# Will this change to a Trainium2 kernel pass its check?

The kernel runs 4 model parts in a row (deberta, vae, musicgen, opt350) on the 8 cores of one Trainium2 chip. It is written with Tile and Bass and kept as a source tree under src/, which a build step joins into one file. The check builds it, runs it in the instruction-level simulator with the race detector on, and compares the outputs with a reference. The source before the change passes.

## The change

~~~diff
--- a/src/common/arena.py
+++ b/src/common/arena.py
@@ -2,7 +2,7 @@
 from concourse import mybir
 import concourse.bass as bass
 from src.common.kit import F32, P
-LIMIT = 206 * 1024
+LIMIT = 207 * 1024
 ALIGN = 64
 @dataclass
 class Buf:
@@ -18,23 +18,29 @@
         for d in self.shape:
             n *= d
         return -(-n // ALIGN) * ALIGN
-def plan(bufs, stages):
-    at = {s: i for i, s in enumerate(stages)}
-    placed = []
-    for b in sorted(bufs, key=lambda b: (-b.bytes() * b.copies, at[b.first])):
+def _first_fit(bufs, at):
+    placed, offsets = [], {}
+    for b in bufs:
         lo, hi, need = at[b.first], at[b.last], b.bytes() * b.copies
         assert lo <= hi, b.name
-        busy = sorted((o.offset, o.offset + o.bytes() * o.copies) for o in placed if at[o.first] <= hi and at[o.last] >= lo)
+        busy = sorted((offsets[o.name], offsets[o.name] + o.bytes() * o.copies) for o in placed if at[o.first] <= hi and at[o.last] >= lo)
         off = 0
         for s, e in busy:
             if off + need <= s:
                 break
             off = max(off, e)
-        b.offset = off
+        offsets[b.name] = off
         placed.append(b)
-    top = max(b.offset + b.bytes() * b.copies for b in placed)
+    return max(offsets[b.name] + b.bytes() * b.copies for b in bufs), offsets
+def plan(bufs, stages):
+    at = {s: i for i, s in enumerate(stages)}
+    size, span = (lambda b: b.bytes() * b.copies), (lambda b: at[b.last] - at[b.first])
+    keys = [lambda b: (-size(b), at[b.first]), lambda b: (-span(b), -size(b)), lambda b: -size(b) * (1 + span(b)), lambda b: (at[b.first], -size(b))]
+    top, offsets = min((_first_fit(sorted(bufs, key=k), at) for k in keys), key=lambda r: r[0])
     assert top <= LIMIT, f"SBUF plan needs {top} bytes of {LIMIT}"
-    return {b.name: b for b in placed}
+    for b in bufs:
+        b.offset = offsets[b.name]
+    return {b.name: b for b in bufs}
 class Arena:
     def __init__(self, tc, sb_pool, ps_pool, table):
         self.tc, self.sb_pool, self.ps_pool, self.table = tc, sb_pool, ps_pool, table
--- a/src/common/exchange.py
+++ b/src/common/exchange.py
@@ -7,6 +7,13 @@
     _broadcast(kit, dst, src, repeat=pattern)
 def scatter(kit, dst, src, pattern):
     _broadcast(kit, dst, src, rearrange=pattern)
+def gather_each(kit, parts):
+    with kit.tc.collective(replica_groups=GROUP, shared_outs=[d for d, _, _ in parts], sems=len(parts)) as cc:
+        incs = [
+            cc.remote_dma_broadcast_einops(dst, src, remote_sem=sem, repeat=pattern) for sem, (dst, src, pattern) in zip(cc.sems, parts)
+        ]
+        for sem, inc, (dst, _, _) in zip(cc.sems, incs, parts):
+            cc.wait_inc(sem, inc, acquire=[dst])
 def _broadcast(kit, dst, src, **how):
     with kit.tc.collective(replica_groups=GROUP, shared_outs=[dst], sems=1) as cc:
         (sem,) = cc.sems
--- a/src/common/norms.py
+++ b/src/common/norms.py
@@ -1,23 +1,29 @@
-from src.common.kit import ACT, ALU, BF16, P
-def columns(kit, v, vb, mean, rstd, out, gain, bias, eps, bank):
+from src.common import order
+from src.common.kit import ACT, ALU, P
+def columns(kit, v, vb, sq, mean, rstd, out, gain, bias, eps, banks):
     nc = kit.nc
     _, tiles, cols = v.shape
     size = tiles * P
-    nc.vector.tensor_copy(vb, v)
-    ps = kit.bank(bank, [P, cols], name="ln")
+    ps = kit.bank(banks[0], [P, cols], name="ln")
     for k in range(tiles):
+        nc.scalar.copy(vb[:, k, :], v[:, k, :])
         nc.tensor.matmul(ps[:], kit.ones[:], vb[:, k, :], start=k == 0, stop=k == tiles - 1)
     nc.vector.tensor_scalar_mul(mean, ps[:], 1.0 / size)
-    nc.vector.tensor_sub(v, v, mean.unsqueeze(1).to_broadcast([P, tiles, cols]))
-    nc.scalar.activation(vb, v, ACT.Square)
-    ps = kit.bank(bank, [P, cols], name="ln")
+    ps = kit.bank(banks[1], [P, cols], name="ln")
     for k in range(tiles):
-        nc.tensor.matmul(ps[:], kit.ones[:], vb[:, k, :], start=k == 0, stop=k == tiles - 1)
-    nc.scalar.activation(rstd, ps[:], ACT.Ln, bias=kit.eps[:, eps : eps + 1], scale=1.0 / size)
-    nc.scalar.activation(rstd, rstd, ACT.Exp, scale=-0.5)
+        nc.vector.tensor_sub(v[:, k, :], v[:, k, :], mean)
+        nc.scalar.activation(sq[:, k, :], v[:, k, :], ACT.Square)
+        nc.tensor.matmul(ps[:], kit.ones[:], sq[:, k, :], start=k == 0, stop=k == tiles - 1)
+    ln_exp(kit, rstd, ps[:], 1.0 / size, eps)
     for k in range(tiles):
         nc.vector.scalar_tensor_tensor(v[:, k, :], v[:, k, :], gain(k), rstd, ALU.mult, ALU.mult)
         nc.scalar.add(out[:, k, :], v[:, k, :], bias(k))
+def ln_exp(kit, out, x, scale, eps):
+    a = kit.nc.scalar
+    load = a.preload_act_table_set("natural_log_exp_and_others")
+    ln = a.activation(out, x, ACT.Ln, bias=kit.eps[:, eps : eps + 1], scale=scale)
+    order.behind(kit, ln, load, "table")
+    a.activation(out, out, ACT.Exp, scale=-0.5)
 def rows(kit, x, out, st, eps, minus_half):
     nc = kit.nc
     width = x.shape[1]
--- a/src/common/stream.py
+++ b/src/common/stream.py
@@ -12,7 +12,7 @@
     return Load(buf, lambda ins: [((slice(0, 1), slice(None)), ins[name][:].rearrange("(a c) -> a c", a=1))])
 class Stream:
     def __init__(self, kit, loads):
-        self.kit, self.todo = kit, list(loads)
+        self.kit, self.todo, self.last = kit, list(loads), None
     def issue(self, upto, gate=None):
         kit = self.kit
         keys = [l.key for l in self.todo]
@@ -22,6 +22,7 @@
             for at, src in load.parts(kit.ins):
                 dma = kit.nc.sync.dma_start(out=t[at], in_=src)
                 order.after(kit, dma, gate, "stream gate")
-                gate = None
+                order.behind(kit, dma, self.last, "stream order")
+                gate, self.last = None, dma
         self.todo = self.todo[n:]
 
--- a/src/deberta/attention.py
+++ b/src/deberta/attention.py
@@ -52,6 +52,9 @@
                 out, kit.state["d_V"][:, b, 64 * h : 64 * h + 64], self.turned[u % 2][:, b, :], start=b == 0, stop=b == KB - 1
             )
         ev.mark("pv", last)
+    def keep_warm(self, n):
+        for _ in range(n):
+            self.kit.nc.tensor.matmul(self.score[0][:, 0:512], self.kit.ones[:], self.kit.filler[:], start=True, stop=True)
     def divide(self, u):
         v, ev, st, prob = self.kit.nc.vector, self.ev, self.st[u % 4], self.prob[u % 3]
         ev.wait(v, "exp", u + 1)
@@ -94,6 +97,8 @@
             for f, u in ((self.divide, k - 2), (self.move_scores, k), (self.move_low, k - 2)):
                 at(u) and f(u)
             at(k - 3) and ends(k - 3) and self.put(k - 3)
+            if k == N + 2:
+                self.keep_warm(26)
             for f, u in ((self.exp, k - 1), (self.move_high, k - 2)):
                 at(u) and f(u)
     def tiles(self):
@@ -106,7 +111,7 @@
         }
 def run(kit):
     kit.state["d_send"] = kit.sb("d_send")
-    kit.nc.gpsimd.memset(kit.state["d_send"][64:128, :, 1, :], 0.0)
+    kit.nc.vector.memset(kit.state["d_send"][64:128, :, 1, :], 0.0)
     p, done = Pipeline(kit), {}
     with kit.tc.tile_critical(name="d_attention", done=done):
         p.run()
--- a/src/deberta/ffn.py
+++ b/src/deberta/ffn.py
@@ -3,10 +3,10 @@
 from src.common.matmul import accumulate
 from src.deberta.config import COLS, EPS, FT, KT
 from src.deberta.plan import VECS
-def layer_norm(kit, v, out, gain, bias, bank):
-    scratch = [kit.sb(n) for n in ("d_vb", "d_mean", "d_rstd")]
+def layer_norm(kit, v, out, gain, bias, banks):
+    scratch = [kit.sb(n) for n in ("d_vb", "d_sq", "d_mean", "d_rstd")]
     norms.columns(
-        kit, v[:], *(s[:] for s in scratch), out[:], lambda k: VECS.column(kit, gain, k), lambda k: VECS.column(kit, bias, k), EPS, bank
+        kit, v[:], *(s[:] for s in scratch), out[:], lambda k: VECS.column(kit, gain, k), lambda k: VECS.column(kit, bias, k), EPS, banks
     )
 def project(kit):
     nc = kit.nc
@@ -19,7 +19,7 @@
         pairs += [(wo[0:64, g, 1, 128 * f : 128 * f + 128], rhs[0:64, g, 1]) for g in range(4)]
         last = accumulate(nc, ps[:], pairs)
         nc.vector.scalar_tensor_tensor(v[:, f, :], ps[:], VECS.column(kit, "o", f), xoT[:, f, :], ALU.add, ALU.add)
-    layer_norm(kit, v, x1, "g_a", "b_a", 4)
+    layer_norm(kit, v, x1, "g_a", "b_a", (4, 5))
     kit.state["d_x1"] = x1
     return last
 def run(kit):
@@ -41,6 +41,6 @@
     v, yT = kit.sb("d_v"), kit.sb("d_yT")
     for f in range(KT):
         nc.vector.scalar_tensor_tensor(v[:, f, :], acc[f // 3][:, f % 3, :], VECS.column(kit, "down", f), x1[:, f, :], ALU.add, ALU.add)
-    layer_norm(kit, v, yT, "g_m", "b_m", 6)
+    layer_norm(kit, v, yT, "g_m", "b_m", (6, 7))
     kit.state["d_yT"] = yT
 
--- a/src/deberta/output.py
+++ b/src/deberta/output.py
@@ -1,4 +1,4 @@
-from src.common import exchange
+from src.common import exchange, order
 from src.common.kit import BF16
 from src.deberta.config import KT
 def rows(kit):
@@ -10,7 +10,8 @@
         ps = kit.bank(6, [128, 3, 128], BF16, "yT")
         for j in range(3):
             for hf in range(2):
-                nc.tensor.transpose(ps[64 * hf : 64 * hf + 64, j, :], cols[:, 3 * half + j, hf, 0:64], kit.ident[:])
+                t = nc.tensor.transpose(ps[64 * hf : 64 * hf + 64, j, :], cols[:, 3 * half + j, hf, 0:64], kit.ident[:])
+                order.behind(kit, t, kit.marks["v_mix"], "output late")
         nc.scalar.copy(y[:, at], ps[:].rearrange("p a b -> p (a b)"))
         ps = kit.bank(7, [128, 2, 3, 128], BF16, "ysT")
         for j in range(3):
--- a/src/deberta/plan.py
+++ b/src/deberta/plan.py
@@ -33,6 +33,7 @@
         Buf("d_down", (FT, D), BF16, "d_load", "d_ffn"),
         Buf("d_v", (KT, COLS), F32, "d_mix", "d_out"),
         Buf("d_vb", (KT, COLS), BF16, "d_mix", "d_out"),
+        Buf("d_sq", (KT, COLS), BF16, "d_mix", "d_out"),
         Buf("d_mean", (COLS,), F32, "d_mix", "d_out"),
         Buf("d_rstd", (COLS,), F32, "d_mix", "d_out"),
         Buf("d_x1", (KT, COLS), BF16, "d_mix", "d_out"),
--- a/src/musicgen/attention.py
+++ b/src/musicgen/attention.py
@@ -83,12 +83,12 @@
     accumulate(kit.nc, ps[:], ((hT[:, k, :], st["m_wv"][:, k, :]) for k in range(KT)))
     kit.nc.scalar.copy(v[:], ps[:])
     mixes = attend(kit, 0, qT, kT, v, st["m_mask"][:])
+    x = project(kit, 0, mixes, st["m_wo"], x, True)
     between[0]()
-    x = project(kit, 0, mixes, st["m_wo"], x, True)
     hT = norm_T(kit, 1, x, 1024, "g_c", "b_c")
     qT = kit.sb("m_qT")
     heads(kit, st["m_wcq"], hT, 2, qT, 0.125)
     mixes = attend(kit, 1, qT, st["m_ckT"], st["m_cv"], None)
+    st["m_x"] = project(kit, 1, mixes, st["m_wco"], x, False)
     between[1]()
-    st["m_x"] = project(kit, 1, mixes, st["m_wco"], x, False)
 
--- a/src/musicgen/load.py
+++ b/src/musicgen/load.py
@@ -1,3 +1,4 @@
+from src.common import order
 from src.common.consts import diagonal
 from src.common.kit import ALU, BF16
 from src.common.matmul import accumulate
@@ -19,7 +20,8 @@
     nc, mem = kit.nc, kit.state["m_mem"]
     ps = kit.bank(6, [128, MT, 128], BF16, "memT")
     for k in range(MT):
-        nc.tensor.transpose(ps[:, k, :], mem[:, 128 * k : 128 * k + 128], kit.ident[:])
+        t = nc.tensor.transpose(ps[:, k, :], mem[:, 128 * k : 128 * k + 128], kit.ident[:])
+        order.behind(kit, t, kit.marks["v_mix"], "memory late")
     memT = kit.sb("m_memT")
     nc.vector.tensor_copy(memT[:], ps[:])
     ckT, cv = kit.sb("m_ckT"), kit.sb("m_cv")
--- a/src/opt350/attention.py
+++ b/src/opt350/attention.py
@@ -55,8 +55,8 @@
 def layer_norm(kit, i, v, out, gain, bias):
     scratch = kit.sb("o_ln", copy=i)
     norms.columns(
-        kit, v[:], kit.sb("o_vb", copy=i)[:], scratch[:, 0, :], scratch[:, 1, :], out[:],
-        lambda k: VECS.column(kit, gain, k), lambda k: VECS.column(kit, bias, k), EPS, 7,
+        kit, v[:], kit.sb("o_vb", copy=i)[:], kit.sb("o_sq", copy=i)[:], scratch[:, 0, :], scratch[:, 1, :], out[:],
+        lambda k: VECS.column(kit, gain, k), lambda k: VECS.column(kit, bias, k), EPS, (6, 7),
     )
 def run(kit):
     nc, st = kit.nc, kit.state
--- a/src/opt350/load.py
+++ b/src/opt350/load.py
@@ -1,3 +1,4 @@
+from src.common import order
 from src.common.consts import diagonal
 from src.common.kit import BF16
 from src.common.stream import Load, row, tiles
@@ -27,6 +28,7 @@
     for i in range(3):
         ps = kit.bank(6 + i % 2, [128, 8, 128], BF16, "kT")
         for j in range(8):
-            nc.tensor.transpose(ps[:, j, :], K[:, 8 * i + j, :], kit.ident[:])
+            t = nc.tensor.transpose(ps[:, j, :], K[:, 8 * i + j, :], kit.ident[:])
+            order.behind(kit, t, kit.marks["m_mix0"], "keys late")
         (nc.scalar.copy if i % 2 else nc.vector.tensor_copy)(KTt[:, 8 * i : 8 * i + 8, 0:128], ps[:])
 
--- a/src/opt350/plan.py
+++ b/src/opt350/plan.py
@@ -28,6 +28,7 @@
         Buf("o_mixes", (8, B), BF16, "o_attn", "o_attn"),
         Buf("o_v", cols, F32, "o_attn", "end", copies=2),
         Buf("o_vb", cols, BF16, "o_attn", "end", copies=2),
+        Buf("o_sq", cols, BF16, "o_attn", "end", copies=2),
         Buf("o_ln", (2, B), F32, "o_attn", "end", copies=2),
         Buf("o_x1", cols, BF16, "o_attn", "end"),
         Buf("o_hf", (FT, B), F32, "o_attn", "end"),
--- a/src/vae/attention.py
+++ b/src/vae/attention.py
@@ -17,21 +17,23 @@
     sq = kit.state["v_bias"][:, 1, :]
     nc.vector.tensor_scalar_mul(sq, VECS.span(kit, "b_q", KT), SCALE)
     spread = lambda v: v.unsqueeze(2).to_broadcast([128, KT, 128])
-    kv, qT = kit.sb("v_kv"), kit.sb("v_qT")
-    out = {}
-    for i, w in enumerate(("v_wk", "v_wq")):
-        ps = kit.bank(2 + i, [128, KT, 128], name="qk")
+    kT, v, qT = kit.sb("v_kv", copy=0), kit.sb("v_kv", copy=1), kit.sb("v_qT")
+    split = lambda t: t[:].rearrange("p (k c) -> p k c", k=KT)
+    def features(w, bank):
+        ps = kit.bank(bank, [128, KT, 128], name="qk")
         for f in range(KT):
             accumulate(nc, ps[:, f, :], ((kit.state[w][:, k, 128 * f : 128 * f + 128], h[:, k, :]) for k in range(KT)))
-        out[w] = ps
+        return ps
+    ps = features("v_wk", 2)
+    nc.vector.tensor_add(split(kT), ps[:], spread(VECS.span(kit, "b_k", KT)))
     ps = kit.bank(4, [128, C], name="v")
     accumulate(nc, ps[:], ((h[:, k, :], kit.state["v_wv"][:, k, :]) for k in range(KT)))
-    nc.vector.tensor_add(kv[:, 0, :].rearrange("p (k c) -> p k c", k=KT), out["v_wk"][:], spread(VECS.span(kit, "b_k", KT)))
-    nc.scalar.copy(kv[:, 1, :], ps[:])
-    kvs = kit.sb("v_kvs")
-    exchange.gather(kit, kvs[:], kv[:], "R p i c -> S p R i c")
-    nc.vector.scalar_tensor_tensor(qT[:], out["v_wq"][:], SCALE, spread(sq), ALU.mult, ALU.add)
-    kit.state.update(v_qT=qT, v_kvs=kvs)
+    nc.scalar.copy(v[:], ps[:])
+    ks, vs = kit.sb("v_kvs", copy=0), kit.sb("v_kvs", copy=1)
+    exchange.gather_each(kit, [(ks[:], kT[:], "R p c -> S p R c"), (vs[:], v[:], "R p c -> S p R c")])
+    ps = features("v_wq", 3)
+    nc.vector.scalar_tensor_tensor(qT[:], ps[:], SCALE, spread(sq), ALU.mult, ALU.add)
+    kit.state.update(v_qT=qT, v_ks=ks, v_vs=vs)
 def turn_x2(kit):
     nc, x2 = kit.nc, kit.state["v_x2"]
     ps = kit.bank(5, [128, C], F32, "x2n")
@@ -40,10 +42,10 @@
     x2n = kit.state["v_x2n"] = kit.sb("v_x2n")
     nc.scalar.copy(x2n[:], ps[:])
 def attend(kit):
-    nc, qT, kvs = kit.nc, kit.state["v_qT"], kit.state["v_kvs"]
+    nc, qT, ks, vs = kit.nc, kit.state["v_qT"], kit.state["v_ks"], kit.state["v_vs"]
     s = kit.bank(0, [128, POS], name="s")
     for r in (0, 4):
-        last = accumulate(nc, s[:, 128 * r : 128 * r + 512], ((qT[:, f, :], kvs[:, r : r + 4, 0, 128 * f : 128 * f + 128]) for f in range(KT)))
+        last = accumulate(nc, s[:, 128 * r : 128 * r + 512], ((qT[:, f, :], ks[:, r : r + 4, 128 * f : 128 * f + 128]) for f in range(KT)))
     kit.mark("v_kvs", last)
     prob, st = kit.sb("v_P"), kit.sb("v_st")
     softmax.rows(kit, s[:], prob[:], st, nc.vector)
@@ -55,7 +57,8 @@
     nc.scalar.copy(PT[:, 4:8, :], ps[:, 4:8, :])
     o = kit.bank(3, [128, KT, 128], name="mix")
     for f in range(KT):
-        accumulate(nc, o[:, f, :], ((kvs[:, r, 1, 128 * f : 128 * f + 128], PT[:, r, :]) for r in range(8)))
+        last = accumulate(nc, o[:, f, :], ((vs[:, r, 128 * f : 128 * f + 128], PT[:, r, :]) for r in range(8)))
+    kit.mark("v_mix", last)
     mixT = kit.sb("v_mixT")
     nc.vector.tensor_add(mixT[:], o[:], VECS.span(kit, "b_v", KT).unsqueeze(2).to_broadcast([128, KT, 128]))
     ps = kit.bank(4, [128, C], name="wo")
--- a/src/vae/plan.py
+++ b/src/vae/plan.py
@@ -29,8 +29,8 @@
         Buf("v_h", (KT, 128), BF16, "v_qkv", "v_qkv"),
         Buf("v_bias", (4, KT), F32, "v_c1", "v_qkv"),
         Buf("v_qT", (KT, 128), BF16, "v_qkv", "v_attn"),
-        Buf("v_kv", (2, C), BF16, "v_qkv", "v_attn"),
-        Buf("v_kvs", (8, 2, C), BF16, "v_qkv", "v_attn"),
+        Buf("v_kv", (C,), BF16, "v_qkv", "v_attn", copies=2),
+        Buf("v_kvs", (8, C), BF16, "v_qkv", "v_attn", copies=2),
         Buf("v_P", (POS,), BF16, "v_attn", "v_attn"),
         Buf("v_PT", (8, 128), BF16, "v_attn", "v_attn"),
         Buf("v_st", (4,), F32, "v_attn", "v_attn"),
~~~

## Review

It adds a mark named v_mix and orders transposes behind it, and behind a mark m_mix0 that the diff does not set, through order.behind. Where in src/ are marks set, and where is each mark read?

~~~text
$ grep -rnE 'marks|\.mark\(|order\.(behind|after)|def (behind|after|mark)|last_on|filler|keep_warm|load\.|output\.' src
src/deberta/layer.py:3:    load.run(kit)
src/deberta/attention.py:36:        ev.mark("s", last)
src/deberta/attention.py:44:                ev.mark("t0" if b < SPLIT else "t1", last)
src/deberta/attention.py:54:        ev.mark("pv", last)
src/deberta/attention.py:58:        ev.mark("rc", v.reciprocal(st[:, 2:3], st[:, 1:2]))
src/deberta/attention.py:60:        ev.mark("nrm", v.tensor_scalar_mul(prob[:], prob[:], st[:, 2:3]))
src/deberta/attention.py:65:        ev.mark("cm", v.tensor_scalar(self.neg[u % 2][:], self.score[u % 2][:], -1.0, 3.0e38, ALU.mult, ALU.min, accum_out=low))
src/deberta/attention.py:69:        ev.mark("e0", v.tensor_copy(self.turned[u % 2][:, 0:SPLIT, :], self.t0))
src/deberta/attention.py:79:        ev.mark("oev", v.tensor_scalar_add(out, self.o[rows].rearrange("p (s c) -> p s c", c=n), bias[rows, :]))
src/deberta/attention.py:83:        ev.mark("exp", a.activation(self.prob[u % 3][:], self.neg[u % 2][:], ACT.Exp, bias=st[:, 0:1], scale=-1.0, accum_out=st[:, 1:2]))
src/deberta/attention.py:87:        ev.mark("e1", a.copy(self.turned[u % 2][:, SPLIT:, :], self.high[:]))
src/musicgen/attention.py:10:    kit.mark("m_in", nc.tensor.matmul(ps[:], kit.state["m_shift"][0:64, :], odd[0:64, 1, :], start=False, stop=True))
src/musicgen/attention.py:72:        kit.mark(f"m_mix{i}", accumulate(nc, ps[:], ((mixes[:, k, :], w[:, k, cols]) for k in range(KT))))
src/vae/conv.py:13:    kit.mark(f"v_gn{i}", first)
src/vae/attention.py:47:    kit.mark("v_kvs", last)
src/schedule.py:19:        loads = d_load.LOADS + v_load.LOADS + m_load.LOADS + o_load.LOADS
src/schedule.py:23:        kit.stream.issue("o_V", gate=kit.marks["v_kvs"])
src/schedule.py:25:        m_load.memory(kit)
src/schedule.py:26:        d_output.rows(kit)
src/schedule.py:33:    v_load.constants(kit)
src/schedule.py:34:    m_load.constants(kit)
src/schedule.py:35:    o_load.constants(kit)
src/schedule.py:37:    o_load.turn_keys(kit)
src/schedule.py:38:    kit.stream.issue("o_down", gate=kit.marks["m_in"])
src/schedule.py:39:    d_output.run(kit)
src/common/warm.py:7:            mm = kit.nc.tensor.matmul(ps[:], kit.ones[:], kit.filler[:], start=True, stop=True)
src/common/warm.py:8:            order.behind(kit, mm, last, "warm")
src/common/kit.py:18:        self._pid, self.marks = {}, {}
src/common/kit.py:23:    def mark(self, name, inst):
src/common/kit.py:24:        self.marks[name] = inst
src/common/stream.py:21:            t = kit.state[load.key] = kit.sb(load.buf)
src/common/stream.py:22:            for at, src in load.parts(kit.ins):
src/common/stream.py:24:                order.after(kit, dma, gate, "stream gate")
src/common/order.py:5:def after(kit, later, earlier, why="hand order"):
src/common/order.py:8:def behind(kit, later, earlier, why="hand order"):
src/common/consts.py:11:        Buf("c_filler", (512,), BF16, first, last),
src/common/consts.py:23:    kit.filler = kit.sb("c_filler")
src/common/consts.py:24:    nc.vector.memset(kit.filler[:], 1.0)
src/common/events.py:5:    def mark(self, kind, inst):
~~~

The marks are stored by kit.py:24, m_mix is set in project at musicgen/attention.py:72, v_kvs at vae/attention.py:47, and the memory, rows and turn_keys calls sit at schedule.py:25, 26 and 37. The order of stages around them is still open: does schedule.py set v_mix and m_mix0 before their readers run, and which stage holds which callback?

~~~text
$ cat -n src/schedule.py | sed -n '1,60p'
1	from src.common import arena, consts, stream
2	from src.deberta import config as d_config, layer as d_layer, load as d_load, output as d_output, plan as d_plan
3	from src.musicgen import config as m_config, layer as m_layer, load as m_load, plan as m_plan
4	from src.opt350 import attention as o_attention, config as o_config, ffn as o_ffn, load as o_load, plan as o_plan
5	from src.vae import config as v_config, layer as v_layer, load as v_load, plan as v_plan
6	STAGES = [
7	    "d_load", "d_qkv", "d_attn", "d_mix", "d_ffn", "d_out", "v_c1", "v_c2", "v_qkv", "v_attn", "v_out",
8	    "m_self", "m_cross", "m_ffn", "o_qkv", "o_attn", "end",
9	]
10	def shard_spec():
11	    return {**d_config.SHARDS, **v_config.SHARDS, **m_config.SHARDS, **o_config.SHARDS}
12	def run(kit):
13	    bufs = consts.bufs(STAGES[0], STAGES[-1]) + d_plan.bufs() + v_plan.bufs() + m_plan.bufs() + o_plan.bufs()
14	    table = arena.plan(bufs, STAGES)
15	    sb_pool, ps_pool = arena.pools(kit.tc)
16	    with sb_pool as sb, ps_pool as ps:
17	        kit.arena = arena.Arena(kit.tc, sb, ps, table)
18	        consts.build(kit)
19	        loads = d_load.LOADS + v_load.LOADS + m_load.LOADS + o_load.LOADS
20	        kit.stream = stream.Stream(kit, loads)
21	        d_layer.run(kit, lambda: constants(kit))
22	        v_layer.run(kit)
23	        kit.stream.issue("o_V", gate=kit.marks["v_kvs"])
24	        m_layer.hand_over(kit)
25	        m_load.memory(kit)
26	        d_output.rows(kit)
27	        m_layer.run(kit, [lambda: between_self_and_cross(kit), lambda: v_layer.store(kit)])
28	        o_attention.run(kit)
29	        o_ffn.run(kit)
30	def constants(kit):
31	    for vecs in (v_plan.VECS, m_plan.VECS, o_plan.VECS):
32	        vecs.load(kit, kit.nc.gpsimd, 7)
33	    v_load.constants(kit)
34	    m_load.constants(kit)
35	    o_load.constants(kit)
36	def between_self_and_cross(kit):
37	    o_load.turn_keys(kit)
38	    kit.stream.issue("o_down", gate=kit.marks["m_in"])
39	    d_output.run(kit)
~~~

schedule.py:22-27 runs vae before memory and rows, so v_mix exists when read if v_layer sets it, and turn_keys comes from between[0]. With the moved calls m_mix0 would be set first if project is its setter. Which banks and tiles do project, attend and norm_T use in musicgen attention?

~~~text
$ cat -n src/musicgen/attention.py | sed -n '1,80p'
1	from src.common import exchange, norms
2	from src.common.kit import ACT, ALU, AX, BF16
3	from src.common.matmul import accumulate
4	from src.musicgen.config import EPS, KT
5	from src.musicgen.plan import VECS
6	def rows_in(kit):
7	    nc, odd = kit.nc, kit.state["m_odd"]
8	    ps = kit.bank(0, [128, 512], name="x")
9	    nc.tensor.matmul(ps[:], kit.ident[0:64, :], odd[0:64, 0, :], start=True, stop=False)
10	    kit.mark("m_in", nc.tensor.matmul(ps[:], kit.state["m_shift"][0:64, :], odd[0:64, 1, :], start=False, stop=True))
11	    x = kit.sb("m_x")
12	    nc.vector.tensor_copy(x[:, 0:512], ps[:])
13	    return x
14	def norm_T(kit, i, x, width, gain, bias):
15	    nc = kit.nc
16	    n = kit.sb("m_n")
17	    norms.rows(kit, x[:, :width], n[:, :width], kit.sb("m_st", copy=i), EPS, kit.state["m_mhalf"][:])
18	    hT = kit.sb("m_hT")
19	    tiles = width // 128
20	    ps = kit.bank(1, [128, tiles, 128], BF16, "nT")
21	    for k in range(tiles):
22	        nc.tensor.transpose(ps[:, k, :], n[:, 128 * k : 128 * k + 128], kit.ident[:])
23	    for k in range(KT):
24	        g, b = VECS.column(kit, gain, k), VECS.column(kit, bias, k)
25	        if k % 2:
26	            nc.scalar.activation(hT[:, k, :], ps[:, k % tiles, :], ACT.Identity, bias=b, scale=g)
27	        else:
28	            nc.vector.tensor_scalar(hT[:, k, :], ps[:, k % tiles, :], g, b, ALU.mult, ALU.add)
29	    return hT
30	def heads(kit, w, hT, bank, out, scale=None):
31	    ps = kit.bank(bank, [128, 128], name="qk")
32	    accumulate(kit.nc, ps[:], ((w[:, k, :], hT[:, k, :]) for k in range(KT)))
33	    if scale is None:
34	        kit.nc.scalar.copy(out[:], ps[:])
35	    else:
36	        kit.nc.vector.tensor_scalar_mul(out[:], ps[:], scale)
37	def attend(kit, i, qT, kT, v, mask):
38	    nc = kit.nc
39	    s = kit.bank(4, [128, 2, 512], name="s")
40	    for h in range(2):
41	        r = slice(64 * h, 64 * h + 64)
42	        nc.tensor.matmul(s[:, h, 0:128], qT[r, :], kT[r, :], start=True, stop=True)
43	    st, prob = kit.sb("m_st", copy=2 + i), kit.sb("m_P")
44	    scores = s[:, :, 0:128]
45	    if mask is not None:
46	        masked = kit.sb("m_s")
47	        nc.vector.tensor_tensor(masked[:], scores, mask.unsqueeze(1).to_broadcast([128, 2, 128]), ALU.min)
48	        scores = masked[:]
49	    nc.vector.tensor_reduce(st[:, 0:2], scores, AX.X, ALU.max, negate=True)
50	    for h in range(2):
51	        nc.scalar.activation(prob[:, h, :], scores[:, h, :], ACT.Exp, bias=st[:, h : h + 1], accum_out=st[:, 2 + h : 3 + h])
52	    nc.vector.reciprocal(st[:, 4:6], st[:, 2:4])
53	    nc.vector.tensor_mul(prob[:], prob[:], st[:, 4:6].unsqueeze(2).to_broadcast([128, 2, 128]))
54	    ps = kit.bank(2, [128, 2, 128], BF16, "pT")
55	    for h in range(2):
56	        nc.tensor.transpose(ps[:, h, :], prob[:, h, :], kit.ident[:])
57	    PT = kit.sb("m_PT")
58	    nc.vector.tensor_copy(PT[:], ps[:])
59	    o = kit.bank(3, [128, 128], name="o")
60	    for h in range(2):
61	        nc.tensor.matmul(o[64 * h : 64 * h + 64, :], v[:, 64 * h : 64 * h + 64], PT[:, h, :], start=True, stop=True)
62	    mixT, mixes = kit.sb("m_mixT", copy=i), kit.sb("m_mixes", copy=i)
63	    nc.vector.tensor_copy(mixT[:], o[:])
64	    exchange.gather(kit, mixes[:], mixT[:], "R p c -> S p R c")
65	    return mixes
66	def project(kit, i, mixes, w, x, twice):
67	    nc = kit.nc
68	    out = kit.sb("m_x", copy=1 - i)
69	    for half in range(2):
70	        ps = kit.bank(6 + half, [128, 512], name="wo")
71	        cols = slice(512 * half, 512 * half + 512)
72	        kit.mark(f"m_mix{i}", accumulate(nc, ps[:], ((mixes[:, k, :], w[:, k, cols]) for k in range(KT))))
73	        nc.vector.tensor_add(out[:, cols], ps[:], x[:, 0:512] if twice else x[:, cols])
74	    return out
75	def run(kit, between):
76	    st = kit.state
77	    x = rows_in(kit)
78	    hT = norm_T(kit, 0, x, 512, "g_a", "b_a")
79	    qT, kT, v = kit.sb("m_qT"), kit.sb("m_kT"), kit.sb("m_v")
80	    heads(kit, st["m_wq"], hT, 2, qT, 0.125)
~~~

The schedule lines show d_output.rows at line 26 before the musicgen layer and d_output.run at line 39 inside the callback, while the diff changes a transpose in output.py. Which tiles, banks and engines do rows and run in output.py use, and which collective do they start?

~~~text
$ cat -n src/deberta/output.py | sed -n '1,60p'
1	from src.common import exchange
2	from src.common.kit import BF16
3	from src.deberta.config import KT
4	def rows(kit):
5	    nc, yT = kit.nc, kit.state["d_yT"]
6	    cols = yT[:].rearrange("p k (hf c) -> p k hf c", hf=2)
7	    y, small = kit.sb("d_yn"), kit.sb("d_ys")
8	    for half in range(2):
9	        at = slice(384 * half, 384 * half + 384)
10	        ps = kit.bank(6, [128, 3, 128], BF16, "yT")
11	        for j in range(3):
12	            for hf in range(2):
13	                nc.tensor.transpose(ps[64 * hf : 64 * hf + 64, j, :], cols[:, 3 * half + j, hf, 0:64], kit.ident[:])
14	        nc.scalar.copy(y[:, at], ps[:].rearrange("p a b -> p (a b)"))
15	        ps = kit.bank(7, [128, 2, 3, 128], BF16, "ysT")
16	        for j in range(3):
17	            for hf in range(2):
18	                nc.tensor.transpose(ps[0:16, hf, j, :], cols[:, 3 * half + j, hf, 64:80], kit.ident[:])
19	        nc.scalar.copy(small[0:16, :, at], ps[0:16].rearrange("p h a b -> p h (a b)"))
20	    kit.state.update(d_yn=y, d_ys=small)
21	def run(kit):
22	    nc, y, small, out = kit.nc, kit.state["d_yn"], kit.state["d_ys"], kit.outs[0]
23	    land, tiny = kit.sb("d_land"), kit.sb("d_tiny")
24	    def sends(r):
25	        return [(land[:, r, :], y[:]), (tiny[16 * r : 16 * r + 16], small[0:16])]
26	    exchange.to_root(kit, [land[:], tiny[:]], sends, "y0")
27	    def store():
28	        nc.sync.dma_start(out=out[256:384, :], in_=y[:])
29	        nc.sync.dma_start(out=out[384:1280, :].rearrange("(r p) c -> p r c", p=128), in_=land[:, 1:8, :])
30	        lines = out[0:256, :].rearrange("(b hf q) c -> b q hf c", b=2, hf=2)
31	        nc.sync.dma_start(out=lines[0, 0:16], in_=small[0:16])
32	        nc.sync.dma_start(out=lines[0, 16:64], in_=tiny[16:64])
33	        nc.sync.dma_start(out=lines[1], in_=tiny[64:128])
34	    exchange.at_root(kit, store)
~~~

attention.py:66-74 shows project in banks 6 and 7 and the m_mix0 mark at line 72; output.py:10 and 15 use banks 6 and 7 as well, and run sends y and small to the root. How does arena.py place a tile and a bank, now that offsets change with the new plan?

~~~text
$ cat -n src/common/arena.py | sed -n '1,80p'
1	from dataclasses import dataclass
2	from concourse import mybir
3	import concourse.bass as bass
4	from src.common.kit import F32, P
5	LIMIT = 206 * 1024
6	ALIGN = 64
7	@dataclass
8	class Buf:
9	    name: str
10	    shape: tuple
11	    dtype: object
12	    first: str
13	    last: str
14	    copies: int = 1
15	    offset: int = -1
16	    def bytes(self):
17	        n = mybir.dt.size(self.dtype)
18	        for d in self.shape:
19	            n *= d
20	        return -(-n // ALIGN) * ALIGN
21	def plan(bufs, stages):
22	    at = {s: i for i, s in enumerate(stages)}
23	    placed = []
24	    for b in sorted(bufs, key=lambda b: (-b.bytes() * b.copies, at[b.first])):
25	        lo, hi, need = at[b.first], at[b.last], b.bytes() * b.copies
26	        assert lo <= hi, b.name
27	        busy = sorted((o.offset, o.offset + o.bytes() * o.copies) for o in placed if at[o.first] <= hi and at[o.last] >= lo)
28	        off = 0
29	        for s, e in busy:
30	            if off + need <= s:
31	                break
32	            off = max(off, e)
33	        b.offset = off
34	        placed.append(b)
35	    top = max(b.offset + b.bytes() * b.copies for b in placed)
36	    assert top <= LIMIT, f"SBUF plan needs {top} bytes of {LIMIT}"
37	    return {b.name: b for b in placed}
38	class Arena:
39	    def __init__(self, tc, sb_pool, ps_pool, table):
40	        self.tc, self.sb_pool, self.ps_pool, self.table = tc, sb_pool, ps_pool, table
41	        self.count = 0
42	    def sb(self, name, copy=0, shape=None, dtype=None):
43	        b = self.table[name]
44	        assert copy < b.copies
45	        self.count += 1
46	        return self.sb_pool.tile(
47	            [P, *(shape or b.shape)], dtype or b.dtype, name=f"{name}_{self.count}", offset=b.offset + copy * b.bytes()
48	        )
49	    def bank(self, first, shape, dtype=F32, name="ps"):
50	        self.count += 1
51	        return self.ps_pool.tile(list(shape), dtype, name=f"{name}_{self.count}", offset=first * 2048)
52	def pools(tc):
53	    return (
54	        tc.tile_pool(name="sb", bufs=1),
55	        tc.tile_pool(name="ps", bufs=1, space=bass.MemoryType.PSUM),
56	    )
~~~

The diff splits the buffers v_kv and v_kvs, adds d_sq and o_sq and recomputes every offset. Which buffers exist in src/, with which shapes, stages and copies, so that the stage ranges can be compared with their readers?

~~~text
$ grep -rnE 'Buf\("' src
src/opt350/plan.py:10:        *(Buf("o_w" + n, (KT, 128), BF16, "v_attn", "o_qkv") for n in ("q", "k", "v")),
src/opt350/plan.py:11:        Buf("o_wo", (KT, D), BF16, "v_attn", "o_attn"),
src/opt350/plan.py:12:        Buf("o_up", (KT, FF), BF16, "v_attn", "end"),
src/opt350/plan.py:13:        Buf("o_down", (FT, D), BF16, "v_attn", "end"),
src/opt350/plan.py:14:        Buf("o_bv", (128,), BF16, "v_attn", "o_qkv"),
src/opt350/plan.py:15:        Buf("o_K", (B, 128), BF16, "v_attn", "m_cross"),
src/opt350/plan.py:16:        Buf("o_V", (B, 128), BF16, "v_attn", "o_attn"),
src/opt350/plan.py:17:        Buf("o_KT", (B, 129), BF16, "m_self", "o_attn"),
src/opt350/plan.py:18:        Buf("o_Q", (B, 64), BF16, "d_load", "o_attn"),
src/opt350/plan.py:19:        Buf("o_vs", (128,), BF16, "d_load", "o_attn"),
src/opt350/plan.py:20:        Buf("o_diag", (B, 2), BF16, "d_load", "o_attn"),
src/opt350/plan.py:21:        Buf("o_new", (B, 2), BF16, "o_attn", "o_attn"),
src/opt350/plan.py:22:        Buf("o_xT", cols, BF16, "o_qkv", "end"),
src/opt350/plan.py:23:        Buf("o_P", (129,), BF16, "o_attn", "o_attn"),
src/opt350/plan.py:24:        Buf("o_PT", (64,), BF16, "o_attn", "o_attn"),
src/opt350/plan.py:25:        Buf("o_st", (4,), F32, "o_attn", "o_attn"),
src/opt350/plan.py:26:        Buf("o_pn", (1,), F32, "o_attn", "o_attn"),
src/opt350/plan.py:27:        Buf("o_mixT", (B,), BF16, "o_attn", "o_attn"),
src/opt350/plan.py:28:        Buf("o_mixes", (8, B), BF16, "o_attn", "o_attn"),
src/opt350/plan.py:29:        Buf("o_v", cols, F32, "o_attn", "end", copies=2),
src/opt350/plan.py:30:        Buf("o_vb", cols, BF16, "o_attn", "end", copies=2),
src/opt350/plan.py:31:        Buf("o_ln", (2, B), F32, "o_attn", "end", copies=2),
src/opt350/plan.py:32:        Buf("o_x1", cols, BF16, "o_attn", "end"),
src/opt350/plan.py:33:        Buf("o_hf", (FT, B), F32, "o_attn", "end"),
src/opt350/plan.py:34:        Buf("o_hid", (FT, B), BF16, "o_attn", "end"),
src/opt350/plan.py:35:        Buf("o_part", cols, F32, "o_attn", "end"),
src/opt350/plan.py:36:        Buf("o_parts", (8, *cols), F32, "o_attn", "end"),
src/opt350/plan.py:37:        Buf("o_y3T", cols, BF16, "end", "end"),
src/opt350/plan.py:38:        Buf("o_y3", (D,), BF16, "end", "end"),
src/deberta/plan.py:14:        Buf("d_xn", (D,), BF16, "d_load", "d_qkv", copies=KB),
src/deberta/plan.py:15:        Buf("d_xT", (KT, S), BF16, "d_load", "d_qkv"),
src/deberta/plan.py:16:        Buf("d_wq", (KT, 256), BF16, "d_load", "d_qkv"),
src/deberta/plan.py:17:        Buf("d_wk", (KT, 256), BF16, "d_load", "d_qkv"),
src/deberta/plan.py:18:        Buf("d_wv", (KT, 192), BF16, "d_load", "d_qkv"),
src/deberta/plan.py:19:        Buf("d_T", (H, T_COLS), BF16, "d_load", "d_attn"),
src/deberta/plan.py:20:        Buf("d_xo", (2, D), BF16, "d_load", "d_attn"),
src/deberta/plan.py:21:        Buf("d_xoT", (KT, COLS), BF16, "d_load", "d_mix"),
src/deberta/plan.py:22:        Buf("d_QT", (2, 640), BF16, "d_qkv", "d_attn"),
src/deberta/plan.py:23:        Buf("d_KT", (2, S), BF16, "d_qkv", "d_attn"),
src/deberta/plan.py:24:        Buf("d_V", (KB, 192), BF16, "d_qkv", "d_attn"),
(129 lines in all)
~~~

arena.py:46-51 gives fixed offsets, and the list of buffers was cut at 40 lines before the musicgen and vae ones; what frees older tiles is not shown in arena.py. Do the stage ranges in deberta/plan.py of d_yT, d_yn, d_ys, d_land and d_tiny reach their readers in output.py after the callbacks move?

~~~text
$ cat -n src/deberta/plan.py | sed -n '10,60p'
10	    whole("up", "deberta_b_up", FT), whole("down", "deberta_b_down", KT), whole("g_m", "deberta_g_m", KT), whole("b_m", "deberta_b_m", KT),
11	])
12	def bufs():
13	    return VECS.bufs() + [
14	        Buf("d_xn", (D,), BF16, "d_load", "d_qkv", copies=KB),
15	        Buf("d_xT", (KT, S), BF16, "d_load", "d_qkv"),
16	        Buf("d_wq", (KT, 256), BF16, "d_load", "d_qkv"),
17	        Buf("d_wk", (KT, 256), BF16, "d_load", "d_qkv"),
18	        Buf("d_wv", (KT, 192), BF16, "d_load", "d_qkv"),
19	        Buf("d_T", (H, T_COLS), BF16, "d_load", "d_attn"),
20	        Buf("d_xo", (2, D), BF16, "d_load", "d_attn"),
21	        Buf("d_xoT", (KT, COLS), BF16, "d_load", "d_mix"),
22	        Buf("d_QT", (2, 640), BF16, "d_qkv", "d_attn"),
23	        Buf("d_KT", (2, S), BF16, "d_qkv", "d_attn"),
24	        Buf("d_V", (KB, 192), BF16, "d_qkv", "d_attn"),
25	        Buf("d_P", (S,), BF16, "d_attn", "d_attn", copies=3),
26	        Buf("d_neg", (S,), F32, "d_attn", "d_attn", copies=2),
27	        Buf("d_PT", (KB, 128), BF16, "d_attn", "d_attn", copies=2),
28	        Buf("d_st", (4,), F32, "d_attn", "d_attn", copies=4),
29	        Buf("d_send", (8, 2, 80), BF16, "d_attn", "d_mix"),
30	        Buf("d_recv", (8, 2, 80), BF16, "d_attn", "d_mix"),
31	        Buf("d_wo", (4, 2, D), BF16, "d_load", "d_mix"),
32	        Buf("d_up", (KT, FF), BF16, "d_load", "d_ffn"),
33	        Buf("d_down", (FT, D), BF16, "d_load", "d_ffn"),
34	        Buf("d_v", (KT, COLS), F32, "d_mix", "d_out"),
35	        Buf("d_vb", (KT, COLS), BF16, "d_mix", "d_out"),
36	        Buf("d_mean", (COLS,), F32, "d_mix", "d_out"),
37	        Buf("d_rstd", (COLS,), F32, "d_mix", "d_out"),
38	        Buf("d_x1", (KT, COLS), BF16, "d_mix", "d_out"),
39	        Buf("d_hid", (FT, COLS), BF16, "d_ffn", "d_ffn"),
40	        Buf("d_yT", (KT, COLS), BF16, "d_ffn", "v_out"),
41	        Buf("d_yn", (D,), BF16, "v_c1", "end"),
42	        Buf("d_ys", (2, D), BF16, "v_c1", "end"),
43	        Buf("d_land", (8, D), BF16, "v_c1", "end"),
44	        Buf("d_tiny", (2, D), BF16, "v_c1", "end"),
45	    ]
~~~

The moved calls in musicgen/attention.py place project before the callbacks that use d_land and before the store of the vae output. Which stage ranges do m_x, m_mixes, m_mem and the other musicgen buffers have?

~~~text
$ cat -n src/musicgen/plan.py | sed -n '8,60p'
8	        *(Buf("m_w" + n, (KT, 128), BF16, "d_ffn", "m_self") for n in ("q", "k", "v")),
9	        Buf("m_wo", (KT, D), BF16, "d_ffn", "m_self"),
10	        Buf("m_wcq", (KT, 128), BF16, "d_ffn", "m_cross"),
11	        Buf("m_wck", (MT, 128), BF16, "d_ffn", "m_cross"),
12	        Buf("m_wcv", (MT, 128), BF16, "d_ffn", "m_cross"),
13	        Buf("m_wco", (KT, D), BF16, "d_ffn", "m_cross"),
14	        Buf("m_up", (KT, 512), BF16, "d_ffn", "m_ffn"),
15	        Buf("m_down", (FT, D), BF16, "d_ffn", "m_ffn"),
16	        Buf("m_mem", (MEM,), BF16, "d_ffn", "m_self"),
17	        Buf("m_memT", (MT, 128), BF16, "v_c1", "m_self"),
18	        Buf("m_shift", (128,), BF16, "d_load", "m_self"),
19	        Buf("m_mask", (128,), F32, "d_load", "m_self"),
20	        Buf("m_odd", (8, 512), BF16, "v_out", "m_self"),
21	        Buf("m_x", (D,), F32, "m_self", "m_ffn", copies=2),
22	        Buf("m_n", (D,), BF16, "m_self", "m_ffn"),
23	        Buf("m_hT", (KT, 128), BF16, "m_self", "m_ffn"),
24	        Buf("m_st", (32,), F32, "m_self", "m_ffn", copies=4),
25	        Buf("m_mhalf", (1,), F32, "d_load", "m_ffn"),
26	        Buf("m_qT", (128,), BF16, "m_self", "m_cross"),
27	        Buf("m_kT", (128,), BF16, "m_self", "m_cross"),
28	        Buf("m_v", (128,), BF16, "m_self", "m_cross"),
29	        Buf("m_ckT", (128,), BF16, "m_self", "m_cross"),
30	        Buf("m_cv", (128,), BF16, "m_self", "m_cross"),
31	        Buf("m_s", (2, 128), F32, "m_self", "m_cross"),
32	        Buf("m_P", (2, 128), BF16, "m_self", "m_cross"),
33	        Buf("m_PT", (2, 128), BF16, "m_self", "m_cross"),
34	        Buf("m_mixT", (128,), BF16, "m_self", "m_cross", copies=2),
35	        Buf("m_mixes", (8, 128), BF16, "m_self", "m_cross", copies=2),
36	        Buf("m_hid", (FT, 128), BF16, "m_ffn", "m_ffn"),
37	        Buf("m_part", (8, 128), F32, "m_ffn", "m_ffn"),
38	        Buf("m_parts", (8, 128), F32, "m_ffn", "m_ffn"),
39	        Buf("m_sum", (128,), BF16, "m_ffn", "m_ffn"),
40	        Buf("m_y2", (8, 128), BF16, "m_ffn", "o_qkv"),
41	    ]
~~~

deberta/plan.py:40 ends d_yT at v_out; musicgen/plan.py:29-30 starts m_ckT and m_cv at m_self, yet schedule.py:25 runs memory before rows reads d_yT at line 26. New offsets may put them on one another. Other hazards: the SBUF top, LayerNorm banks, keep_warm on score[0], two-semaphore gather, table preload. Which vae buffers and sizes enter the plan?

~~~text
$ cat -n src/vae/plan.py | sed -n '1,60p'
1	from src.common.arena import Buf
2	from src.common.kit import BF16, F32
3	from src.common.vectors import Pack, whole
4	from src.vae.config import C, KT, POS
5	VECS = Pack("v_vecs", "d_load", "v_out", [whole(k, "vae_" + k, KT) for k in (
6	    "g_r1", "b_r1", "b_c1c", "time", "g_r2", "b_r2", "b_c2c", "g_at", "b_at", "b_q", "b_k", "b_v")])
7	def bufs():
8	    sq = (KT, C)
9	    return VECS.bufs() + [
10	        Buf("v_c1", (3, *sq), BF16, "d_attn", "v_c1"),
11	        Buf("v_c2", (3, *sq), BF16, "d_attn", "v_c2"),
12	        Buf("v_wq", sq, BF16, "d_attn", "v_qkv"),
13	        Buf("v_wk", sq, BF16, "d_attn", "v_qkv"),
14	        Buf("v_wv", sq, BF16, "d_attn", "v_qkv"),
15	        Buf("v_wo", sq, BF16, "d_attn", "v_out"),
16	        Buf("v_bo", (C,), BF16, "d_attn", "v_out"),
17	        Buf("v_mask", (18,), F32, "d_load", "v_c2"),
18	        Buf("v_group", (128,), F32, "d_load", "v_qkv"),
19	        Buf("v_mhalf", (KT,), F32, "d_load", "v_qkv"),
20	        Buf("v_xT", (KT, 128), BF16, "d_ffn", "v_qkv"),
21	        Buf("v_ex", (KT, 4), F32, "v_c1", "v_qkv", copies=3),
22	        Buf("v_all", (8, KT, 4), F32, "v_c1", "v_qkv", copies=3),
23	        Buf("v_gn", (136,), F32, "v_c1", "v_qkv", copies=3),
24	        Buf("v_stat", (KT, 6), F32, "v_c1", "v_qkv", copies=3),
25	        Buf("v_ends", (2, KT), F32, "v_c1", "v_c2"),
26	        Buf("v_wide", (KT, 130), BF16, "v_c1", "v_c2", copies=2),
27	        Buf("v_x2", (KT, 128), F32, "v_c2", "v_out"),
28	        Buf("v_x2n", (C,), F32, "v_c2", "v_out"),
29	        Buf("v_h", (KT, 128), BF16, "v_qkv", "v_qkv"),
30	        Buf("v_bias", (4, KT), F32, "v_c1", "v_qkv"),
31	        Buf("v_qT", (KT, 128), BF16, "v_qkv", "v_attn"),
32	        Buf("v_kv", (2, C), BF16, "v_qkv", "v_attn"),
33	        Buf("v_kvs", (8, 2, C), BF16, "v_qkv", "v_attn"),
34	        Buf("v_P", (POS,), BF16, "v_attn", "v_attn"),
35	        Buf("v_PT", (8, 128), BF16, "v_attn", "v_attn"),
36	        Buf("v_st", (4,), F32, "v_attn", "v_attn"),
37	        Buf("v_mixT", (KT, 128), BF16, "v_attn", "v_out"),
38	        Buf("v_y1", (C,), BF16, "v_out", "end"),
39	        Buf("v_land", (8, C), BF16, "v_out", "end"),
40	    ]
~~~

Sizes are needed to place d_yT against m_ckT and m_cv under the four sort keys of the diff. What values do the dimension names have?

~~~text
$ grep -rnE '^[A-Z][A-Z_0-9]*(, [A-Z][A-Z_0-9]*)* = |^cols|Buf\("c_|Buf\([a-z]|def bufs|size_of|self\.cols|self\.width' src
src/opt350/config.py:2:B, D, FF, PAST = 24, 1024, 512, 128
src/opt350/config.py:3:KT, FT = D // 128, FF // 128
src/opt350/config.py:4:EPS = 0
src/opt350/config.py:5:SHARDS = {f"opt350_w_{n}": (None, ALL) for n in ("q", "k", "v", "up")} | {
src/opt350/plan.py:5:VECS = Pack("o_vecs", "d_load", "end", [whole(k, "opt350_b_" + k, 1) for k in ("q", "k")] + [whole("b_up", "opt350_b_up", FT)] + [
src/opt350/plan.py:7:def bufs():
src/opt350/load.py:12:LOADS = [Load("o_K", cache_parts("opt350_k_past")), Load("o_V", cache_parts("opt350_v_past"))]
src/deberta/config.py:1:S, D, FF = 1280, 768, 3072
src/deberta/config.py:2:H, E = 3, 64
src/deberta/config.py:3:KT, KB, FT = D // 128, S // 128, FF // 128
src/deberta/config.py:4:M = 5
src/deberta/config.py:5:COLS, HALF = 160, 80
src/deberta/config.py:6:T_COLS = S + 1024
src/deberta/config.py:7:EPS = 0
src/deberta/config.py:8:QUAD = ("core_b", "hbm")
src/deberta/config.py:9:SHARDS = {
src/deberta/plan.py:5:VECS = Pack("d_vecs", "d_load", "d_out", [
src/deberta/plan.py:12:def bufs():
src/deberta/attention.py:6:CHUNKS = ((0, 512), (512, 512), (1024, 256))
src/deberta/attention.py:7:UNITS = [(h, m) for m in range(5) for h in (0, 1)] + [(2, m) for m in range(5)]
src/deberta/attention.py:8:N = len(UNITS)
src/deberta/attention.py:9:SPLIT = 3
src/deberta/attention.py:10:KINDS = ("s", "cm", "exp", "rc", "nrm", "t0", "t1", "e0", "e1", "pv", "oev")
src/deberta/load.py:50:LOADS = [Load("d_wo", wo_parts), tiles("d_up", "deberta_w_up", 1), tiles("d_down", "deberta_w_down", 6)]
src/musicgen/config.py:2:T, D, MEM, FF = 128, 1024, 768, 512
src/musicgen/config.py:3:H, E = 2, 64
src/musicgen/config.py:4:KT, MT, FT = D // 128, MEM // 128, FF // 128
src/musicgen/config.py:5:EPS = 1e-05
src/musicgen/config.py:6:HUGE = 3.0e38
src/musicgen/config.py:7:SHARDS = {f"musicgen_w_{n}": (None, ALL) for n in ("q", "k", "v", "cq", "ck", "cv", "up")} | {"musicgen_w_down": (ALL, None)}
src/musicgen/plan.py:5:VECS = Pack("m_vecs", "d_load", "m_ffn", [whole(k, "musicgen_" + k, KT) for k in ("g_a", "b_a", "g_c", "b_c", "g_m", "b_m")])
src/musicgen/plan.py:6:def bufs():
src/musicgen/load.py:6:LOADS = [Load("m_mem", lambda ins: [((slice(None),), ins["musicgen_mem"][:, :])])]
src/vae/config.py:1:C, KT, POS = 512, 4, 1024
src/vae/config.py:2:EPS = 1e-06
src/vae/config.py:3:SCALE = 0.044194174
src/vae/config.py:4:HALF = 64
src/vae/config.py:5:SHARDS = {}
src/vae/plan.py:5:VECS = Pack("v_vecs", "d_load", "v_out", [whole(k, "vae_" + k, KT) for k in (
src/vae/plan.py:7:def bufs():
(70 lines in all)
~~~

The lines gave the vae sizes. By hand key three packs stage d_ffn without gaps, with d_yT (6*160*2=1920 bytes) directly after m_wcv, so m_ckT likely falls into bytes that d_yT leaves at v_out. What do the Tile pages say of a new tile whose offset overlaps an older tile that is still read later?

~~~text
$ grep -rnE '[Oo]verlap.*(tile|offset|releas|slot)|(release|free)[a-z]*.*(overlap|offset|last use|deadlock)|[Dd]eadlock.*(tile|pool|slot|release)|already released|after release' docs
(library or docs, not printed)
~~~

The search pointed to docs/trainium-docs/programming-models/02-tile.md line 48, on tiles placed by offset whose bytes overlap, with waits added for tiles written earlier. The remaining question is what that page says of a later use of the older tile, as rows would make of d_yT after memory wrote m_ckT: a refused build, a cycle, or a bad read?

~~~text
$ cat -n docs/trainium-docs/programming-models/02-tile.md | sed -n '40,66p'
(library or docs, not printed)
~~~

Line 48 of the page answers it: the first write of a tile waits for the last use of tiles written earlier on its bytes. So m_ckT would wait for the transposes of rows. Where memory accumulates ckT and cv was not read; banks 6 or 7 are likely. Does the check of the changed kernel report a cycle?

## Verdict

1. The change picks the best of four packings, so every SBUF offset may move. Formerly one size-first order placed all tiles.
2. Weighing most: deberta/plan.py:40 ends d_yT at v_out, musicgen/plan.py:29-30 starts m_ckT and m_cv at m_self, but schedule.py:25-26 runs memory before rows, which reads d_yT (output.py:5-18). The stage ranges permit sharing.
3. By hand, the key size*(1+span) packs stage d_ffn tightest. d_yT then follows m_wcv. At m_self the lower holes are filled, so the 256-byte m_ckT and m_cv likely fall into the 1920 bytes of d_yT. Sizes in consts.py other than c_filler were not read.
4. Tile then makes the first write of m_ckT wait for the last transpose of rows. Those need banks 6 and 7 (output.py:10, 15). If memory holds ckT or cv in one of them, that bank is freed only by the copy into m_ckT or m_cv: a cycle.
5. Marks: m_mix0 is set at musicgen/attention.py:72 before the moved between[0]; v_mix is set in vae at schedule.py:22. These order edges point backward in program order and add no cycle.
6. Open: the LayerNorm banks (4, 5) and (6, 7), keep_warm on score[0], the table preload, and the two semaphores of gather_each were not read. They weigh less.

Forecast: deadlock.

## The check

~~~text
tile_stack_deberta_vae_musicgen_opt350.py: 40 modules, 1432 lines
E   concourse.bass_interp.DeadlockException: Deadlock detected!
E   Tile yT_229_2250 (needed by I-2251, InstMatmult from src/deberta/output.py:13) is waiting for a slot of tag 'offset=12288 bytes=2048 bufs=1 align_bytes=32' of pool 'ps' (bufs=1); all of that tag's slots are held by ck_225_2232.
E   Tile ysT_230_2258 (needed by I-2259, InstMatmult from src/deberta/output.py:19) is waiting for a slot of tag 'offset=14336 bytes=2048 bufs=1 align_bytes=32' of pool 'ps' (bufs=1); all of that tag's slots are held by cv_226_2240.
E   Tile m_ckT_223_2230 (needed by I-2239, InstTensorCopy from src/musicgen/load.py:30) is waiting for a slot of tag 'offset=179968 bytes=256 bufs=1 align_bytes=32' of pool 'sb' (bufs=1); live tiles on the bytes of that tag's free slots: d_yT_160_1768.
E   Tile m_cv_224_2231 (needed by I-2247, InstTensorCopy from src/musicgen/load.py:33) is waiting for a slot of tag 'offset=180224 bytes=256 bufs=1 align_bytes=32' of pool 'sb' (bufs=1); live tiles on the bytes of that tag's free slots: d_yT_160_1768.
E   If the tiles on a line above must be live at the same time, raise bufs= for their tag or give some of them another tag.
E   If tiles on the same bytes must be live at the same time, give one of them other bytes, for example with offset= or a larger ring window.
Core 0 deadlocked waiting for tile slot yT_229_2250 (space=PSUM, bytes=262144, tag=Some("offset=12288 bytes=2048 bufs=1 align_bytes=32_ps_98")) in I-2251
Core 0 deadlocked waiting for tile slot ysT_230_2258 (space=PSUM, bytes=262144, tag=Some("offset=14336 bytes=2048 bufs=1 align_bytes=32_ps_98")) in I-2259
Core 0 deadlocked waiting for tile slot m_ckT_223_2230 (space=SB, bytes=32768, tag=Some("offset=179968 bytes=256 bufs=1 align_bytes=32_sb_95")) in I-2239
Core 0 deadlocked waiting for tile slot m_cv_224_2231 (space=SB, bytes=32768, tag=Some("offset=180224 bytes=256 bufs=1 align_bytes=32_sb_95")) in I-2247
(cores stuck: [0]; every core's waits and its program are in check.log)
1 failed
~~~

## Finding the cause

The check answered yes: the message shows m_ckT at offset 179968 waiting on d_yT, and yT in bank 6 waiting on ck, with cv in bank 7. In which order do the lines of memory in musicgen/load.py allocate and write those tiles?

~~~text
$ cat -n src/musicgen/load.py | sed -n '16,40p'
16	    nc.gpsimd.affine_select(out=mask[:], in_=mask[:], pattern=[[-1, 128]], base=0, channel_multiplier=1, compare_op=ALU.is_ge, fill=-HUGE)
17	    nc.vector.memset(mhalf[:], -0.5)
18	    kit.state.update(m_shift=shift, m_mask=mask, m_mhalf=mhalf)
19	def memory(kit):
20	    nc, mem = kit.nc, kit.state["m_mem"]
21	    ps = kit.bank(6, [128, MT, 128], BF16, "memT")
22	    for k in range(MT):
23	        t = nc.tensor.transpose(ps[:, k, :], mem[:, 128 * k : 128 * k + 128], kit.ident[:])
24	        order.behind(kit, t, kit.marks["v_mix"], "memory late")
25	    memT = kit.sb("m_memT")
26	    nc.vector.tensor_copy(memT[:], ps[:])
27	    ckT, cv = kit.sb("m_ckT"), kit.sb("m_cv")
28	    ps = kit.bank(6, [128, 128], name="ck")
29	    accumulate(nc, ps[:], ((kit.state["m_wck"][:, k, :], memT[:, k, :]) for k in range(MT)))
30	    nc.scalar.copy(ckT[:], ps[:])
31	    ps = kit.bank(7, [128, 128], name="cv")
32	    accumulate(nc, ps[:], ((memT[:, k, :], kit.state["m_wcv"][:, k, :]) for k in range(MT)))
33	    nc.scalar.copy(cv[:], ps[:])
34	    kit.state.update(m_ckT=ckT, m_cv=cv)
~~~

A longer range for d_yT must cover each of its uses and must not hide another tile whose range ends at v_out and is used later. Where in src/ are d_yT, v_x2, v_x2n, v_mixT, v_wo and v_bo used?

~~~text
$ grep -rnE 'd_yT|v_x2|v_mixT|v_wo|v_bo"' src
src/deberta/output.py:5:    nc, yT = kit.nc, kit.state["d_yT"]
src/deberta/layer.py:7:    kit.stream.issue("v_bo")
src/deberta/plan.py:41:        Buf("d_yT", (KT, COLS), BF16, "d_ffn", "v_out"),
src/deberta/ffn.py:41:    v, yT = kit.sb("d_v"), kit.sb("d_yT")
src/deberta/ffn.py:45:    kit.state["d_yT"] = yT
src/vae/plan.py:15:        Buf("v_wo", sq, BF16, "d_attn", "v_out"),
src/vae/plan.py:16:        Buf("v_bo", (C,), BF16, "d_attn", "v_out"),
src/vae/plan.py:27:        Buf("v_x2", (KT, 128), F32, "v_c2", "v_out"),
src/vae/plan.py:28:        Buf("v_x2n", (C,), F32, "v_c2", "v_out"),
src/vae/plan.py:37:        Buf("v_mixT", (KT, 128), BF16, "v_attn", "v_out"),
src/vae/conv.py:42:    yT, xT = kit.state["d_yT"], kit.sb("v_xT")
src/vae/conv.py:71:    x2, stat = kit.sb("v_x2"), kit.sb("v_stat", copy=2)
src/vae/conv.py:75:    kit.state.update(v_x2=x2, v_bias=shift, v_stat=stat)
src/vae/attention.py:8:    nc, x2 = kit.nc, kit.state["v_x2"]
src/vae/attention.py:38:    nc, x2 = kit.nc, kit.state["v_x2"]
src/vae/attention.py:42:    x2n = kit.state["v_x2n"] = kit.sb("v_x2n")
src/vae/attention.py:62:    mixT = kit.sb("v_mixT")
src/vae/attention.py:65:    pairs = [(mixT[:, f, :], kit.state["v_wo"][:, f, :]) for f in range(KT)]
src/vae/attention.py:66:    accumulate(nc, ps[:], [(kit.ones[0:1, :], kit.state["v_bo"][0:1, :])] + pairs)
src/vae/attention.py:68:    nc.vector.tensor_add(y1[:], ps[:], kit.state["v_x2n"][:])
src/vae/load.py:30:LOADS += [tiles("v_w" + n, "vae_w_" + n) for n in ("k", "q", "v", "o")] + [row("v_bo", "vae_b_o")]
~~~

The lines show memory allocating both m_ckT and m_cv at load.py:27 and writing them at lines 30 and 33; the uses of d_yT are in ffn.py, conv.py:42 and rows at output.py:5. Does a range that reaches m_self end the cycle and still fit the limit?

The message names four slots: m_ckT and m_cv wait for d_yT on bytes 179968 to 180479, yT of rows waits for ck in bank 6, and ysT waits for cv in bank 7. schedule.py:25 runs memory first; load.py:30 and 33 copy ck and cv into m_ckT and m_cv. Those copies wait until rows (schedule.py:26) has read d_yT for the last time, and the transposes of rows at output.py:13 and 19 need the banks that ck and cv hold. The plan declares d_yT dead after v_out although rows is called after memory, which writes m_ckT and m_cv, declared from m_self on. These ranges do not overlap, so the plan may let the tiles share bytes; the message shows that under the changed source, where arena.py takes the smallest of four placements, they did.

~~~diff
--- a/src/deberta/plan.py
+++ b/src/deberta/plan.py
@@ -38,7 +38,7 @@
         Buf("d_rstd", (COLS,), F32, "d_mix", "d_out"),
         Buf("d_x1", (KT, COLS), BF16, "d_mix", "d_out"),
         Buf("d_hid", (FT, COLS), BF16, "d_ffn", "d_ffn"),
-        Buf("d_yT", (KT, COLS), BF16, "d_ffn", "v_out"),
+        Buf("d_yT", (KT, COLS), BF16, "d_ffn", "m_self"),
         Buf("d_yn", (D,), BF16, "v_c1", "end"),
         Buf("d_ys", (2, D), BF16, "v_c1", "end"),
         Buf("d_land", (8, D), BF16, "v_c1", "end"),
~~~

The check likely passes: m_ckT and m_cv can no longer share bytes with d_yT, so their copies release banks 6 and 7 to rows. The peak stage d_ffn holds the same tiles as before, so the plan likely stays below 207 KiB.

~~~text
tile_stack_deberta_vae_musicgen_opt350.py: 40 modules, 1432 lines
Relative error of output 0 in the simulator: 3.257e-03
Relative error of output 1 in the simulator: 3.986e-03
Relative error of output 2 in the simulator: 4.686e-03
Relative error of output 3 in the simulator: 1.006e-02
1 passed
~~~

## Why

The plan ended d_yT at v_out, but schedule.py calls memory before rows, which still reads d_yT. In the changed source m_ckT (offset 179968) and m_cv (180224) lay on bytes of d_yT. Their copies at load.py:30 and 33 waited for d_yT, while the transposes of rows at output.py:13 and 19 waited for banks 6 and 7, held by ck and cv. Tile's scheduler reported this deadlock at the build. Extending d_yT to m_self was the one edit, and the check passed; the runs do not isolate what moved the tiles together. With memory called ahead of rows, the build failed where m_ckT and m_cv shared bytes with d_yT, and the check passed with the range to m_self; the source before the change passed with the shorter range.

Read before the verdict: src/schedule.py:1-60, src/musicgen/attention.py:1-80, src/deberta/output.py:1-60, src/common/arena.py:1-80, src/deberta/plan.py:10-60, src/musicgen/plan.py:8-60, src/vae/plan.py:1-60, docs/trainium-docs/programming-models/02-tile.md:40-66.
